# Will this change to a Trainium2 kernel pass its check?

The kernel runs 3 model parts in a row (whispd, granmoe, helium) on the 8 cores of one Trainium2 chip. It is written with Tile and Bass and kept as a source tree under src/, which a build step joins into one file. The check builds it, runs it in the instruction-level simulator with the race detector on, and compares the outputs with a reference. The source before the change passes.

## The change

~~~diff
--- a/src/schedule.py
+++ b/src/schedule.py
@@ -44,12 +44,9 @@
     cross_kv.turned(k, 0, index)
     cross_kv.lifted(k, 0)
     norms.first_gains(k)
+    qkv.seed(k)
+    biases.keys(k)
     norms.turn_in(k)
-    qkv.seed(k)
-    wait(k, k.pe, ("vec.values", 48))
-    for n in (0, 1):
-        biases.emit(k, n)
-        biases.copied(k, n)
     qkv.queries(k, index)
     qkv.keys(k, index)
     cross_kv.product_keys(k, 0, index)
@@ -60,9 +57,10 @@
     self_attn.scores(k)
     cross_kv.keys_copied(k, 0)
     self_attn.maxima(k)
-    consts.below_keys(k, 0, 6)
+    consts.below_keys(k, 0, 3)
     qkv.values(k, index)
     self_attn.rows(k)
+    biases.values(k)
     self_attn.shift(k)
     cross_kv.product_keys(k, 1, index)
     self_attn.mix(k)
@@ -84,11 +82,11 @@
         cross_kv.product_values(k, i, index)
         cross_kv.values_copied(k, i)
         if i == 2:
-            consts.below_keys(k, 6, 9)
+            consts.below_keys(k, 3, 7)
             out_proj.seed_x(k, index)
         if i == 3:
             cross_kv.piece(k, 0)
-            consts.below_keys(k, 9, 12)
+            consts.below_keys(k, 7, 12)
     norms.other_gains(k)
 def cross_attention(k, index):
     t = k.t
@@ -96,18 +94,18 @@
     cross_kv.product_values(k, 5, index)
     cross_q.seed(k)
     wait(k, k.pe, ("kv.vals", 5))
-    warm.spin(k, NORM, bank=3)
+    warm.spin(k, 6, bank=3)
     norms.before_cross(k)
     cross_kv.keys_copied(k, 5)
     cross_kv.values_copied(k, 5)
     cross_kv.piece(k, 1)
     cross_q.emit(k, index)
-    out_proj.seed_bias(k)
-    cross_attn.emit(k)
+    warm.spin(k, 8, bank=6)
+    cross_attn.emit(k, lambda: out_proj.seed_bias(k))
     cross_attn.finish(k)
     out_proj.gather(k, "heads2", t.mix_t2, t.mix_all2, ("cross.mix_t", 1))
     mlp.seed(k)
-    warm.spin(k, 18, bank=3)
+    warm.spin(k, 36, bank=3)
     granmoe_tokens.gain(k)
     fold.expert(k, 0, index)
     consts.emit_folds(k)
--- a/src/whispd/biases.py
+++ b/src/whispd/biases.py
@@ -2,19 +2,25 @@
 from src.common.matmul import row
 from src.common.order import wait
 from src.whispd.config import B_CK, B_CV, B_K, B_V, E
-def emit(k, n):
-    t, bank, ones = k.t, k.ps[(5, 6)[n]], k.t.ones
-    first_k, first_v = ((B_CK, B_CV), (B_K, B_V))[n]
-    for h in range(3):
-        at = E if h == 1 else 0
-        row(k.pe, bank[at : at + E, 192 + h : 193 + h], t.rows[0:1, first_k + h * E : first_k + h * E + E], ones[0:1, 0:1], opens=h < 2)
-    row(k.pe, bank[:, 0:192], ones[0:1, 0:128], t.rows[0:1, first_v : first_v + 192], opens=True).then_inc(k.sem("bias.pe"), 1)
-def copied(k, n):
-    t, bank = k.t, k.ps[(5, 6)[n]]
-    wait(k, k.dve, ("bias.pe", n + 1))
-    k.dve.tensor_copy(out=t.k_bias[0:E, n, 0:3:2], in_=bank[0:E, 192:195:2]).then_inc(k.sem("bias.dve"), 1)
-    k.dve.tensor_copy(out=t.k_bias[E : 2 * E, n, 1:2], in_=bank[E : 2 * E, 193:194]).then_inc(k.sem("bias.dve"), 1)
-    k.dve.tensor_copy(out=t.v_bias[:, n, :], in_=bank[:, 0:192]).then_inc(k.sem("bias.dve"), 1)
+def keys(k):
+    t, dve, bank = k.t, k.dve, k.ps[6]
+    for n, first in enumerate((B_CK, B_K)):
+        for h in range(3):
+            at, column = E if h == 1 else 0, 3 * n + h
+            last = row(k.pe, bank[at : at + E, column : column + 1], t.rows[0:1, first + h * E : first + h * E + E], t.ones[0:1, 0:1], opens=column < 2)
+    last.then_inc(k.sem("bias.pe"), 1)
+    wait(k, dve, ("bias.pe", 1))
+    by_head = bank[:, 0:6].rearrange("e (n h) -> e n h", n=2)
+    for some, heads in ((slice(0, E), slice(0, 3, 2)), (slice(E, 2 * E), slice(1, 2))):
+        dve.tensor_copy(out=t.k_bias[some, :, heads], in_=by_head[some, :, heads]).then_inc(k.sem("bias.dve"), 1)
+def values(k):
+    t, bank = k.t, k.ps[6]
+    wait(k, k.pe, ("vec.values", 48), ("bias.dve", 2))
+    for n, first in enumerate((B_CV, B_V)):
+        last = row(k.pe, bank[:, 192 * n : 192 * n + 192], t.ones[0:1, 0:128], t.rows[0:1, first : first + 192], opens=n == 0)
+    last.then_inc(k.sem("bias.pe"), 1)
+    wait(k, k.dve, ("bias.pe", 2))
+    k.dve.tensor_copy(out=t.v_bias[:].rearrange("p n v -> p (n v)"), in_=bank[:, 0:384]).then_inc(k.sem("bias.dve"), 1)
 def keys_out(k, out, bank, n, width, sem):
     t, dve = k.t, k.dve
     both = bank[0:E, 0 : 2 * width].rearrange("e (h r) -> e h r", h=2)
--- a/src/whispd/cross_attn.py
+++ b/src/whispd/cross_attn.py
@@ -1,5 +1,5 @@
 from concourse import mybir
-from src.common import exchange, softmax
+from src.common import exchange, softmax, warm
 from src.common.kinds import FREE
 from src.common.matmul import chain
 from src.common.order import wait
@@ -53,9 +53,13 @@
         last = chain(k.pe, k.ps[6][0:ROWS, h * WIDE : h * WIDE + WIDE], [(t.probs_c[:, h, i, :], values(t, i)[:, h, :])], opens=h == 0 and i == 0)
     if h == HEADS - 1:
         last.then_inc(k.sem("cross.pv"), 1)
-def emit(k):
+def emit(k, beside):
     for n in range(7):
         scores(k, n)
+        if n == 1:
+            beside()
+        if 1 < n < 6:
+            warm.spin(k, 4, bank=6)
     max_row(k, 0)
     row_copy(k, 0)
     shifted(k, 0, 0)
--- a/src/whispd/cross_kv.py
+++ b/src/whispd/cross_kv.py
@@ -24,7 +24,8 @@
     t, ps, mem_t = k.t, k.ps[5 + i % 2], k.t.mem_t[:, i % 2]
     if i == 0:
         need(k, k.pe, index, "wck.0")
-        wait(k, k.pe, ("bias.dve", 6))
+    if i == 1:
+        wait(k, k.pe, ("bias.dve", 3))
     wait(k, k.pe, ("kv.keys", max(2 * i - 2, 0)), ("kv.mem_t", i + 1))
     for n, (out, cols) in enumerate(pair_and_third(ps, 128)):
         last = chain(k.pe, out, [(t.wck[:, c, cols], mem_t[:, c, :]) for c in range(6)], opens=n == 0)
@@ -36,7 +37,7 @@
     wait(k, k.pe, ("kv.vals", max(i - 1, 0)))
     chain(k.pe, k.ps[VALUES[i]][:, 0:192], [(mem_t[:, c, :], t.wcv[:, c, :]) for c in range(6)], opens=True).then_inc(k.sem("kv.pv"), 1)
 def keys_copied(k, i):
-    wait(k, k.dve, ("kv.pk", i + 1), ("bias.dve", 3))
+    wait(k, k.dve, ("kv.pk", i + 1), ("bias.dve", 2))
     biases.keys_out(k, k.t.keys_c[0:E, i], k.ps[5 + i % 2], 0, 128, k.sem("kv.keys"))
 def values_copied(k, i):
     wait(k, k.act, ("kv.pv", i + 1))
--- a/src/whispd/qkv.py
+++ b/src/whispd/qkv.py
@@ -27,7 +27,7 @@
     k.act.copy(out=t.queries[0:E, 1, :], in_=bank[E : 2 * E, mine]).then_inc(act, 1)
 def keys(k, index):
     _products(k, index, 2, "wk", True)
-    wait(k, k.dve, ("qkv.pe", 2), ("bias.dve", 6))
+    wait(k, k.dve, ("qkv.pe", 2), ("bias.dve", 2))
     biases.keys_out(k, k.t.keys[0:E], k.ps[2], 1, 192, k.sem("qkv.dve"))
 def values(k, index):
     t, pe, bank = k.t, k.pe, k.ps[3]
--- a/src/whispd/self_attn.py
+++ b/src/whispd/self_attn.py
@@ -55,7 +55,7 @@
         for h in range(HEADS):
             last = chain(pe, ps[5][0:ROWS, h * WIDE : h * WIDE + WIDE], [(t.probs[:, j, h * 96 : h * 96 + 96], t.values[:, j, h, :])], opens=j == 0 and h == 0)
     last.then_inc(done, 1)
-    k.dve.wait_ge(done, 6)
+    wait(k, k.dve, ("self.pe", 6), ("bias.dve", 3))
     mixed = ps[5][0:ROWS, 0 : HEADS * WIDE].rearrange("q (h e) -> q h e", h=HEADS)
     softmax.divide(k.dve, t.mixed[:].rearrange("q (h e) -> q h e", h=HEADS), mixed, t.inverse[:], k.sem("self.dve"), 2, t.v_bias[0:ROWS, 1, :])
 def turned(k):
~~~

## Review

The diff reorders calls in src/schedule.py around the bias rows, warm spins and bank 6. This look asks in which order PE, DVE and the other engines receive their work.

~~~text
$ cat -n src/schedule.py | sed -n '1,80p'
1	from src.common import consts, exchange, stream, tables, vectors, warm
2	from src.common.order import wait
3	from src.granmoe import combine, experts, fold
4	from src.granmoe import loads as granmoe_loads
5	from src.granmoe import tokens as granmoe_tokens
6	from src.helium import attend, cache, output
7	from src.helium import loads as helium_loads
8	from src.helium import qkv as helium_qkv
9	from src.helium import tokens as helium_tokens
10	from src.whispd import biases, cross_attn, cross_kv, cross_q, handover, loads, mlp, norms, out_proj, qkv, self_attn
11	NORM = 18
12	def emit(k):
13	    early, late = granmoe_loads.weights(k)
14	    every = loads.weights(k) + early + helium_loads.caches(k) + late + helium_loads.weights(k)
15	    index = {load.name: i for i, load in enumerate(every)}
16	    enter(k, every)
17	    whispd(k, index)
18	    granmoe(k, index)
19	    helium(k, index)
20	    settle(k)
21	def enter(k, every):
22	    stream.issue(k, every, 0, 1)
23	    vectors.fetch(k, k.sp, "gain", loads.group(k, "gain"))
24	    stream.issue(k, every, 1)
25	    tables.logs(k)
26	    k.locate()
27	    vectors.fetch(k, k.pool, "keys", loads.group(k, "keys"))
28	    consts.emit(k)
29	    vectors.fetch(k, k.pool, "values", loads.group(k, "values"))
30	    exchange.meet(k)
31	    for name in ("cross", "mlp"):
32	        vectors.fetch(k, k.pool, name, loads.group(k, name))
33	    vectors.fetch(k, k.pool, "granmoe", granmoe_loads.vectors(k))
34	    vectors.fetch(k, k.pool, "helium", helium_loads.vectors(k))
35	def whispd(k, index):
36	    self_attention(k, index)
37	    cross_attention(k, index)
38	    feed_forward(k, index)
39	def self_attention(k, index):
40	    t = k.t
41	    wait(k, k.pe, ("consts.pool", 1), ("consts.dve", 2))
42	    norms.statistics(k, index)
43	    norms.normalize(k)
44	    cross_kv.turned(k, 0, index)
45	    cross_kv.lifted(k, 0)
46	    norms.first_gains(k)
47	    norms.turn_in(k)
48	    qkv.seed(k)
49	    wait(k, k.pe, ("vec.values", 48))
50	    for n in (0, 1):
51	        biases.emit(k, n)
52	        biases.copied(k, n)
53	    qkv.queries(k, index)
54	    qkv.keys(k, index)
55	    cross_kv.product_keys(k, 0, index)
56	    cross_kv.product_values(k, 0, index)
57	    cross_kv.values_copied(k, 0)
58	    cross_kv.turned(k, 1, index)
59	    cross_kv.lifted(k, 1)
60	    self_attn.scores(k)
61	    cross_kv.keys_copied(k, 0)
62	    self_attn.maxima(k)
63	    consts.below_keys(k, 0, 6)
64	    qkv.values(k, index)
65	    self_attn.rows(k)
66	    self_attn.shift(k)
67	    cross_kv.product_keys(k, 1, index)
68	    self_attn.mix(k)
69	    cross_kv.turned(k, 2, index)
70	    cross_kv.lifted(k, 2)
71	    cross_kv.product_values(k, 1, index)
72	    cross_kv.values_copied(k, 1)
73	    self_attn.turned(k)
74	    cross_kv.keys_copied(k, 1)
75	    out_proj.gather(k, "heads", t.mix_t, t.mix_all, ("self.dve", 7))
76	    source_tiles(k, index)
77	    out_proj.project(k, "heads", index, "wo", 2, t.mix_all)
78	def source_tiles(k, index):
79	    for i in range(2, 5):
80	        cross_kv.turned(k, i + 1, index)
~~~

The schedule has queries, keys and product_keys 0 after the bias rows on PE, and maxima, qkv.values and rows before the new biases.values. Product_keys and product_values are in the hunk of src/whispd/cross_kv.py. Which banks do they and turned use, with which waits, and on which engines?

~~~text
$ cat -n src/whispd/cross_kv.py | sed -n '1,60p'
1	from src.common import exchange
2	from src.common.matmul import chain
3	from src.common.order import wait
4	from src.common.stream import need
5	from src.common.transpose import turn
6	from src.whispd import biases
7	from src.whispd.config import E, HEADS, WIDE
8	from src.whispd.qkv import pair_and_third
9	OWN = 6
10	PIECES = ((0, 4), (4, 6))
11	VALUES = (3, 2, 3, 2, 3, 7)
12	def values(t, i):
13	    return t.values_c[:, i, 0 : HEADS * WIDE].rearrange("p (h e) -> p h e", h=HEADS)
14	def turned(k, i, index):
15	    t = k.t
16	    need(k, k.pe, index, f"mem.{(0, 1, 1, 3, 3, 3)[i]}")
17	    wait(k, k.pe, ("kv.mem_t", i))
18	    turn(k.pe, [(k.pb[7][:, c * 128 : c * 128 + 128], t.mem[:, i, c:768:6]) for c in range(6)], t.ident).then_inc(k.sem("kv.turned"), 1)
19	def lifted(k, i):
20	    t = k.t
21	    wait(k, k.act, ("kv.turned", i + 1), ("kv.pv", max(i - 1, 0)))
22	    k.act.copy(out=t.mem_t[:, i % 2], in_=k.pb[7][:, 0:768].rearrange("p (c r) -> p c r", c=6)).then_inc(k.sem("kv.mem_t"), 1)
23	def product_keys(k, i, index):
24	    t, ps, mem_t = k.t, k.ps[5 + i % 2], k.t.mem_t[:, i % 2]
25	    if i == 0:
26	        need(k, k.pe, index, "wck.0")
27	        wait(k, k.pe, ("bias.dve", 6))
28	    wait(k, k.pe, ("kv.keys", max(2 * i - 2, 0)), ("kv.mem_t", i + 1))
29	    for n, (out, cols) in enumerate(pair_and_third(ps, 128)):
30	        last = chain(k.pe, out, [(t.wck[:, c, cols], mem_t[:, c, :]) for c in range(6)], opens=n == 0)
31	    last.then_inc(k.sem("kv.pk"), 1)
32	def product_values(k, i, index):
33	    t, mem_t = k.t, k.t.mem_t[:, i % 2]
34	    if i == 0:
35	        need(k, k.pe, index, "wcv.0")
36	    wait(k, k.pe, ("kv.vals", max(i - 1, 0)))
37	    chain(k.pe, k.ps[VALUES[i]][:, 0:192], [(mem_t[:, c, :], t.wcv[:, c, :]) for c in range(6)], opens=True).then_inc(k.sem("kv.pv"), 1)
38	def keys_copied(k, i):
39	    wait(k, k.dve, ("kv.pk", i + 1), ("bias.dve", 3))
40	    biases.keys_out(k, k.t.keys_c[0:E, i], k.ps[5 + i % 2], 0, 128, k.sem("kv.keys"))
41	def values_copied(k, i):
42	    wait(k, k.act, ("kv.pv", i + 1))
43	    by_head = k.ps[VALUES[i]][:, 0:192].rearrange("r (h e) -> r h e", h=HEADS)
44	    k.act.copy(out=values(k.t, i)[:, :, 0:E], in_=by_head).then_inc(k.sem("kv.vals"), 1)
45	def piece(k, n):
46	    t, (lo, hi) = k.t, PIECES[n]
47	    wait(k, k.pool, ("kv.keys", 2 * hi), ("kv.vals", hi))
48	    flat = lambda ap: ap.rearrange("p i h e -> p (i h e)")
49	    exchange.across_halves(k, f"kv.in{n}", [
50	        (flat(t.keys_c[0:E, OWN + lo : OWN + hi]), flat(t.keys_c[0:E, lo:hi])),
51	        tuple(t.values_c[:, a + lo : a + hi].rearrange("p i w -> p (i w)") for a in (OWN, 0)),
52	    ])
~~~

The schedule runs norms.turn_in, qkv.seed and qkv.keys around the moved bias rows. The question for src/whispd/qkv.py, a file in the diff: which vectors do seed, queries and keys wait for, and which banks do they write?

~~~text
$ cat -n src/whispd/qkv.py | sed -n '1,60p'
1	from src.common.kinds import ds
2	from src.common.matmul import chain, row
3	from src.common.order import wait
4	from src.common.stream import need
5	from src.whispd import biases
6	from src.whispd.config import B_Q, E, ROWS
7	def pair_and_third(bank, n):
8	    return ((bank[:, 0:n], slice(0, 2 * E)), (bank[0:E, n : 2 * n], slice(2 * E, 3 * E)))
9	def seed(k):
10	    wait(k, k.pe, ("vec.keys", 48))
11	    for i, (out, cols) in enumerate(pair_and_third(k.ps[4], 192)):
12	        row(k.pe, out, k.t.rows[0:1, B_Q + cols.start : B_Q + cols.stop], k.t.ones[0:1, 0:192], opens=i == 0)
13	def _products(k, index, bank, name, opens):
14	    t, pe = k.t, k.pe
15	    need(k, pe, index, name + ".0")
16	    for i, (out, cols) in enumerate(pair_and_third(k.ps[bank], 192)):
17	        last = chain(pe, out, [(getattr(t, name)[:, c, cols], t.h_t[:, c, :]) for c in range(6)], opens=opens and i == 0)
18	    last.then_inc(k.sem("qkv.pe"), 1)
19	def queries(k, index):
20	    t, act, bank = k.t, k.sem("qkv.act"), k.ps[4]
21	    wait(k, k.pe, ("ln_a.lo", 3), ("ln_a.hi", 3))
22	    _products(k, index, 4, "wq", False)
23	    k.act.wait_ge(k.sem("qkv.pe"), 1)
24	    mine = ds(k.at.act_rows, 96)
25	    both = bank[0:E, 0:384].rearrange("e (h q) -> e h q", h=2)
26	    k.act.copy(out=t.queries[0:E, 0:3:2, :], in_=both[:, :, mine]).then_inc(act, 1)
27	    k.act.copy(out=t.queries[0:E, 1, :], in_=bank[E : 2 * E, mine]).then_inc(act, 1)
28	def keys(k, index):
29	    _products(k, index, 2, "wk", True)
30	    wait(k, k.dve, ("qkv.pe", 2), ("bias.dve", 6))
31	    biases.keys_out(k, k.t.keys[0:E], k.ps[2], 1, 192, k.sem("qkv.dve"))
32	def values(k, index):
33	    t, pe, bank = k.t, k.pe, k.ps[3]
34	    need(k, pe, index, "wv.0")
35	    wait(k, pe, ("kv.vals", 1))
36	    for j in range(2):
37	        last = chain(pe, bank[0:ROWS, j * 192 : j * 192 + 192], [(t.h_t[:, c, j * 96 : j * 96 + 96], t.wv[:, c, :]) for c in range(6)], opens=j == 0)
38	    last.then_inc(k.sem("qkv.pe"), 1)
39	    k.act.wait_ge(k.sem("qkv.pe"), 3)
40	    k.act.copy(out=t.values[:, :, :, 0:E], in_=bank[0:ROWS, 0:384].rearrange("r (j h e) -> r j h e", j=2, h=3)).then_inc(k.sem("qkv.act"), 1)
~~~

The values of qkv wait for kv.vals 1, and seed waits for vec.keys 48 and opens bank 4. Two of the warm.spin lines that the diff adds name bank 6. What does spin in src/common/warm.py write, and with which waits?

~~~text
$ cat -n src/common/warm.py | sed -n '1,30p'
1	def spin(k, count, bank=7):
2	    for _ in range(count):
3	        k.pe.matmul(k.ps[bank][:, 0:128], lhsT=k.t.ident[:], rhs=k.t.ident[:], start=True, stop=True, skip_group_check=True)
~~~

The cross_kv lines put product_keys 5 in bank 6 (5 + 5 % 2), with product 1 there too. Which banks does src/whispd/cross_attn.py read and write, and what orders PE behind the DVE copy of bank 6 when the new spins sit between the scores?

~~~text
$ cat -n src/whispd/cross_attn.py | sed -n '1,80p'
1	from concourse import mybir
2	from src.common import exchange, softmax
3	from src.common.kinds import FREE
4	from src.common.matmul import chain
5	from src.common.order import wait
6	from src.common.transpose import turn
7	from src.whispd.config import E, HEADS, ROWS, SCALE, TILES, WIDE
8	from src.whispd.cross_kv import values
9	ROUNDS = 3
10	ORDER = ((0, 0), (0, 1), (1, 0), (1, 1), (0, 2), (1, 2), (2, 0), (2, 1), (2, 2))
11	RING = 2
12	SHIFTED = (5, 7)
13	def scores(k, n):
14	    t, (h, j) = k.t, ORDER[n]
15	    bank = k.ps[2 + n % RING]
16	    if n < ORDER.index((0, j)) + 1:
17	        wait(k, k.pe, *(((("cq.act", 2), ("kv.keys", 8), ("consts.below", 12)), (("kv.keys", 12),), ())[j]))
18	        if j:
19	            exchange.landed(k, k.pe, f"kv.in{j - 1}", 2 * exchange.EACH)
20	    if n >= RING:
21	        wait(k, k.pe, ("cross.max", n - RING + 1))
22	    chain(k.pe, bank[0:ROWS, :].rearrange("q (i r) -> q i r", i=4), [(t.queries_c[:, h, :], t.keys_c[:, 4 * j : 4 * j + 4, h, :])], opens=True).then_inc(k.sem("cross.s"), 1)
23	    k.dve.wait_ge(k.sem("cross.s"), n + 1)
24	    at = ROUNDS * h + j
25	    softmax.negated_max(k.dve, t.neg9[:, at : at + 1], bank[0:ROWS, :]).then_inc(k.sem("cross.max"), 1)
26	    if j == ROUNDS - 1:
27	        k.dve.wait_ge(k.sem("cross.max"), n + 1)
28	        k.dve.tensor_reduce(out=t.neg[:, h : h + 1], in_=t.neg9[:, 3 * h : 3 * h + 3], axis=FREE, op=mybir.AluOpType.min).then_inc(k.sem("cross.min"), 1)
29	def max_row(k, h):
30	    t = k.t
31	    wait(k, k.pe, ("cross.min", h + 1), ("cross.row", h))
32	    src = k.ps[4][E : E + 1, h * 96 : h * 96 + 96]
33	    softmax.max_row(k.pe, src, t.neg[:, h : h + 1], t.ident).then_inc(k.sem("cross.r"), 1)
34	def row_copy(k, h):
35	    k.act.wait_ge(k.sem("cross.r"), h + 1)
36	    k.act.copy(out=k.t.queries_c[E : E + 1, h, :], in_=k.ps[4][E : E + 1, h * 96 : h * 96 + 96]).then_inc(k.sem("cross.row"), 1)
37	def shifted(k, h, j):
38	    t, u = k.t, ROUNDS * h + j
39	    bank = k.ps[SHIFTED[u % 2]]
40	    wait(k, k.pe, ("cross.exp", u - 1) if u >= 2 else ("kv.vals", 6))
41	    wait(k, k.pe, ("cross.row", h + 1))
42	    for i in range(4):
43	        last = k.pe.matmul(bank[:, i * 96 : i * 96 + 96], lhsT=t.keys_c[:, 4 * j + i, h, :], rhs=t.queries_c[:, h, :], start=i == 0, stop=True, skip_group_check=True)
44	    last.then_inc(k.sem("cross.st"), 1)
45	    k.act.wait_ge(k.sem("cross.st"), u + 1)
46	    out = t.probs_c[:, h, 4 * j : 4 * j + 4, :]
47	    softmax.weights(k.act, out, bank[:, 0:384].rearrange("r (i q) -> r i q", i=4), SCALE).then_inc(k.sem("cross.exp"), 1)
48	def mix(k, h):
49	    t = k.t
50	    for i in range(TILES):
51	        if i % 4 == 0:
52	            wait(k, k.pe, ("cross.exp", ROUNDS * h + i // 4 + 1))
53	        last = chain(k.pe, k.ps[6][0:ROWS, h * WIDE : h * WIDE + WIDE], [(t.probs_c[:, h, i, :], values(t, i)[:, h, :])], opens=h == 0 and i == 0)
54	    if h == HEADS - 1:
55	        last.then_inc(k.sem("cross.pv"), 1)
56	def emit(k):
57	    for n in range(7):
58	        scores(k, n)
59	    max_row(k, 0)
60	    row_copy(k, 0)
61	    shifted(k, 0, 0)
62	    scores(k, 7)
63	    max_row(k, 1)
64	    row_copy(k, 1)
65	    shifted(k, 0, 1)
66	    scores(k, 8)
67	    shifted(k, 0, 2)
68	    shifted(k, 1, 0)
69	    mix(k, 0)
70	    shifted(k, 1, 1)
71	    shifted(k, 1, 2)
72	    max_row(k, 2)
73	    row_copy(k, 2)
74	    mix(k, 1)
75	    for j in range(ROUNDS):
76	        shifted(k, 2, j)
77	    mix(k, 2)
78	def finish(k):
79	    t = k.t
80	    wait(k, k.dve, ("cross.pv", 1))
~~~

Qkv.seed now opens bank 4 before norms.turn_in, and biases.keys writes bank 6 before it. The question for src/whispd: which lines name a PSUM bank or one of its views, and who uses 4 and 6 near those places?

~~~text
$ grep -rnE 'ps\[|pb\[|bank=|k\.ps|k\.pb|def below_keys|"bias\.|B_K|B_CK|B_V|B_CV' src/whispd
src/whispd/cross_attn.py:15:    bank = k.ps[2 + n % RING]
src/whispd/cross_attn.py:32:    src = k.ps[4][E : E + 1, h * 96 : h * 96 + 96]
src/whispd/cross_attn.py:36:    k.act.copy(out=k.t.queries_c[E : E + 1, h, :], in_=k.ps[4][E : E + 1, h * 96 : h * 96 + 96]).then_inc(k.sem("cross.row"), 1)
src/whispd/cross_attn.py:39:    bank = k.ps[SHIFTED[u % 2]]
src/whispd/cross_attn.py:53:        last = chain(k.pe, k.ps[6][0:ROWS, h * WIDE : h * WIDE + WIDE], [(t.probs_c[:, h, i, :], values(t, i)[:, h, :])], opens=h == 0 and i == 0)
src/whispd/cross_attn.py:81:    mixed = k.ps[6][0:ROWS, 0 : HEADS * WIDE].rearrange("q (h e) -> q h e", h=HEADS)
src/whispd/cross_attn.py:84:    turn(k.pe, [(k.pb[2][0:32, j * 96 : j * 96 + 96], t.mixed[:, j:192:6]) for j in range(6)], t.ident).then_inc(k.sem("cross.turned"), 1)
src/whispd/cross_attn.py:86:    k.dve.tensor_copy(out=t.mix_t2[:], in_=k.pb[2][0:32, 0:576]).then_inc(k.sem("cross.mix_t"), 1)
src/whispd/cross_q.py:9:    for i, (out, cols) in enumerate(pair_and_third(k.ps[4], 96)):
src/whispd/cross_q.py:12:    t, ps = k.t, k.ps[4]
src/whispd/cross_q.py:21:    k.act.copy(out=t.queries_c[0:E, 0:3:2, :], in_=ps[0:E, 0:192].rearrange("e (h q) -> e h q", h=2)).then_inc(k.sem("cq.act"), 1)
src/whispd/cross_q.py:22:    k.act.copy(out=t.queries_c[0:E, 1, :], in_=ps[E : 2 * E, 0:96]).then_inc(k.sem("cq.act"), 1)
src/whispd/cross_kv.py:18:    turn(k.pe, [(k.pb[7][:, c * 128 : c * 128 + 128], t.mem[:, i, c:768:6]) for c in range(6)], t.ident).then_inc(k.sem("kv.turned"), 1)
src/whispd/cross_kv.py:22:    k.act.copy(out=t.mem_t[:, i % 2], in_=k.pb[7][:, 0:768].rearrange("p (c r) -> p c r", c=6)).then_inc(k.sem("kv.mem_t"), 1)
src/whispd/cross_kv.py:24:    t, ps, mem_t = k.t, k.ps[5 + i % 2], k.t.mem_t[:, i % 2]
src/whispd/cross_kv.py:27:        wait(k, k.pe, ("bias.dve", 6))
src/whispd/cross_kv.py:37:    chain(k.pe, k.ps[VALUES[i]][:, 0:192], [(mem_t[:, c, :], t.wcv[:, c, :]) for c in range(6)], opens=True).then_inc(k.sem("kv.pv"), 1)
src/whispd/cross_kv.py:39:    wait(k, k.dve, ("kv.pk", i + 1), ("bias.dve", 3))
src/whispd/cross_kv.py:40:    biases.keys_out(k, k.t.keys_c[0:E, i], k.ps[5 + i % 2], 0, 128, k.sem("kv.keys"))
src/whispd/cross_kv.py:43:    by_head = k.ps[VALUES[i]][:, 0:192].rearrange("r (h e) -> r h e", h=HEADS)
src/whispd/handover.py:23:    warm.spin(k, 14, bank=4)
src/whispd/handover.py:27:        chain(k.pe, k.ps[2 + bank][0:OWN, 0 : hi - lo], [(t.fold24[:], t.slices[:, lo:hi])], opens=True).then_inc(k.sem("hand.pe"), 1)
src/whispd/handover.py:29:    k.act.copy(out=t.own[:, 0:512], in_=k.ps[2][0:OWN, :]).then_inc(k.sem("hand.act"), 1)
src/whispd/handover.py:31:    k.dve.tensor_copy(out=t.own[:, 512:768], in_=k.ps[3][0:OWN, 0:256]).then_inc(k.sem("hand.dve"), 1)
src/whispd/config.py:5:B_Q, B_K, B_V, B_CQ, B_CK, B_CV = (192 * i for i in range(6))
src/whispd/mlp.py:14:        row(k.pe, k.ps[6 + bank][0:ROWS, 0 : hi - lo], t.quarter[0:1, 0:96], t.rows[0:1, B_DOWN + lo : B_DOWN + hi], opens=True)
src/whispd/mlp.py:16:    return k.ps[4 + m // 3][:, m % 3 * 96 : m % 3 * 96 + 96]
src/whispd/mlp.py:31:        k.act.activation(out=t.hid_t[:, 3 * i : 3 * i + 3, :], in_=k.ps[4 + i][:, 0:288].rearrange("f (m q) -> f m q", m=3), func=FN.Gelu_apprx_tanh).then_inc(k.sem("mlp.act"), 1)
src/whispd/mlp.py:35:        k.act.mul(k.t.quarter_x[:, lo:hi], k.ps[bank][0:ROWS, 0 : hi - lo], 0.25).then_inc(k.sem("mlp.quarter"), 1)
src/whispd/mlp.py:43:            last = chain(k.pe, k.ps[6 + bank][0:ROWS, 0 : hi - lo], [(t.hid_t[:, m, :], t.wdown[:, m, lo:hi])])
src/whispd/mlp.py:47:        k.dve.tensor_tensor(out=t.part[:, lo:hi], in0=k.ps[6 + bank][0:ROWS, 0 : hi - lo], in1=t.quarter_x[:, lo:hi], op=ADD).then_inc(k.sem("mlp.part"), 1)
src/whispd/biases.py:4:from src.whispd.config import B_CK, B_CV, B_K, B_V, E
src/whispd/biases.py:6:    t, bank, ones = k.t, k.ps[(5, 6)[n]], k.t.ones
src/whispd/biases.py:7:    first_k, first_v = ((B_CK, B_CV), (B_K, B_V))[n]
src/whispd/biases.py:11:    row(k.pe, bank[:, 0:192], ones[0:1, 0:128], t.rows[0:1, first_v : first_v + 192], opens=True).then_inc(k.sem("bias.pe"), 1)
src/whispd/biases.py:13:    t, bank = k.t, k.ps[(5, 6)[n]]
src/whispd/biases.py:14:    wait(k, k.dve, ("bias.pe", n + 1))
src/whispd/biases.py:15:    k.dve.tensor_copy(out=t.k_bias[0:E, n, 0:3:2], in_=bank[0:E, 192:195:2]).then_inc(k.sem("bias.dve"), 1)
src/whispd/biases.py:16:    k.dve.tensor_copy(out=t.k_bias[E : 2 * E, n, 1:2], in_=bank[E : 2 * E, 193:194]).then_inc(k.sem("bias.dve"), 1)
src/whispd/biases.py:17:    k.dve.tensor_copy(out=t.v_bias[:, n, :], in_=bank[:, 0:192]).then_inc(k.sem("bias.dve"), 1)
(69 lines in all)
~~~

In cross_attn, ORDER[1] is (0, 1), so scores 1 waits for kv.keys 12 before the spins of 2 to 5, but the eight spins in bank 6 stand before scores 0. Does anything in src/whispd/cross_q.py make PE wait for the DVE copy of keys_copied 5 from bank 6?

~~~text
$ cat -n src/whispd/cross_q.py | sed -n '1,30p'
1	from src.common.matmul import chain, row
2	from src.common.order import wait
3	from src.common.prenorm import ORDER, ready
4	from src.common.stream import need
5	from src.whispd.config import B_CQ, E
6	from src.whispd.qkv import pair_and_third
7	def seed(k):
8	    wait(k, k.pe, ("vec.cross", 48), ("self.dve", 7))
9	    for i, (out, cols) in enumerate(pair_and_third(k.ps[4], 96)):
10	        row(k.pe, out, k.t.rows[0:1, B_CQ + cols.start : B_CQ + cols.stop], k.t.ones[0:1, 0:96], opens=i == 0)
11	def emit(k, index):
12	    t, ps = k.t, k.ps[4]
13	    need(k, k.pe, index, "wcq.0")
14	    for out, cols in pair_and_third(ps, 96):
15	        for c in ORDER:
16	            if cols.start == 0:
17	                ready(k, k.pe, "ln_c", c)
18	            last = chain(k.pe, out, [(t.wcq[:, c, cols], t.h_t[:, c, 0:96])])
19	    last.then_inc(k.sem("cq.pe"), 1)
20	    k.act.wait_ge(k.sem("cq.pe"), 1)
21	    k.act.copy(out=t.queries_c[0:E, 0:3:2, :], in_=ps[0:E, 0:192].rearrange("e (h q) -> e h q", h=2)).then_inc(k.sem("cq.act"), 1)
22	    k.act.copy(out=t.queries_c[0:E, 1, :], in_=ps[E : 2 * E, 0:96]).then_inc(k.sem("cq.act"), 1)
~~~

This look asks, from the calls norms.turn_in and norms.before_cross in src/schedule.py, which banks the norms use, what they wait for, and whether their last write follows or precedes keys_copied 5 on DVE.

~~~text
$ cat -n src/whispd/norms.py | sed -n '1,80p'
1	from src.common import prenorm
2	from src.common.order import wait
3	from src.common.stream import need
4	from src.whispd import config as c
5	from src.whispd.out_proj import residual
6	def _of(k, first):
7	    return k.t.gains[:, first : first + 6]
8	def _tiles(k):
9	    return [[(k.t.x[:, i, lo : lo + 384], lo, []) for lo in (0, 384)] for i in range(2)]
10	def statistics(k, index):
11	    need(k, k.dve, index, "x")
12	    prenorm.statistics(k, "ln_a", _tiles(k))
13	def normalize(k):
14	    prenorm.normalize(k, "ln_a", _tiles(k))
15	def first_gains(k):
16	    t = k.t
17	    k.dve.wait_ge(k.sem("vec.gain"), 32)
18	    k.dve.tensor_copy(out=t.gains[:, 0:12], in_=t.gains_in[:, 0:12]).then_inc(k.sem("gains.dve"), 1)
19	def turn_in(k):
20	    t = k.t
21	    k.dve.wait_ge(k.sem("gains.dve"), 1)
22	    k.act.wait_ge(k.sem("gains.dve"), 1)
23	    ready = [[("ln_a.dve", 8 + 2 * i), ("consts.pool", 1)] for i in range(2)]
24	    prenorm.transposed(k, "ln_a", 2, _of(k, c.GAIN_A), _of(k, c.BIAS_A), 2, t.h_t, ready)
25	def other_gains(k):
26	    wait(k, k.dve, ("vec.cross", 48), ("vec.mlp", 80))
27	    k.dve.tensor_copy(out=k.t.gains[:, 12:36], in_=k.t.gains_in[:, 12:36]).then_inc(k.sem("gains.dve"), 1)
28	    k.dve.wait_ge(k.sem("gains.dve"), 2)
29	    k.act.wait_ge(k.sem("gains.dve"), 2)
30	def before_cross(k):
31	    prenorm.residual(k, "ln_c", residual(k, "heads"), _of(k, c.GAIN_C), _of(k, c.BIAS_C), 2, k.t.h_t[:, :, 0:96])
32	def before_mlp(k):
33	    prenorm.residual(k, "ln_m", residual(k, "heads2"), _of(k, c.GAIN_M), _of(k, c.BIAS_M), 2, k.t.h_t[:, :, 0:96])
~~~

Cross_q.emit makes PE wait for wcq.0 and the ln_c marks, and on those lines for no kv.keys. Where do product_keys 5, before_cross, keys_copied 5 and the moved seed_bias stand in the rest of src/schedule.py?

~~~text
$ cat -n src/schedule.py | sed -n '78,130p'
78	def source_tiles(k, index):
79	    for i in range(2, 5):
80	        cross_kv.turned(k, i + 1, index)
81	        cross_kv.lifted(k, i + 1)
82	        cross_kv.product_keys(k, i, index)
83	        cross_kv.keys_copied(k, i)
84	        cross_kv.product_values(k, i, index)
85	        cross_kv.values_copied(k, i)
86	        if i == 2:
87	            consts.below_keys(k, 6, 9)
88	            out_proj.seed_x(k, index)
89	        if i == 3:
90	            cross_kv.piece(k, 0)
91	            consts.below_keys(k, 9, 12)
92	    norms.other_gains(k)
93	def cross_attention(k, index):
94	    t = k.t
95	    cross_kv.product_keys(k, 5, index)
96	    cross_kv.product_values(k, 5, index)
97	    cross_q.seed(k)
98	    wait(k, k.pe, ("kv.vals", 5))
99	    warm.spin(k, NORM, bank=3)
100	    norms.before_cross(k)
101	    cross_kv.keys_copied(k, 5)
102	    cross_kv.values_copied(k, 5)
103	    cross_kv.piece(k, 1)
104	    cross_q.emit(k, index)
105	    out_proj.seed_bias(k)
106	    cross_attn.emit(k)
107	    cross_attn.finish(k)
108	    out_proj.gather(k, "heads2", t.mix_t2, t.mix_all2, ("cross.mix_t", 1))
109	    mlp.seed(k)
110	    warm.spin(k, 18, bank=3)
111	    granmoe_tokens.gain(k)
112	    fold.expert(k, 0, index)
113	    consts.emit_folds(k)
114	    cache.rotation(k)
115	    out_proj.project(k, "heads2", index, "wco", 6, t.mix_all2)
116	def feed_forward(k, index):
117	    warm.spin(k, NORM, bank=3)
118	    norms.before_mlp(k)
119	    tables.gelu(k)
120	    mlp.up(k, index)
121	    mlp.quarter(k)
122	    tables.logs(k)
123	    mlp.down(k, index)
124	    handover.scatter(k)
125	    fold.expert(k, 1, index)
126	    handover.emit(k)
127	def granmoe(k, index):
128	    cache.zeros(k)
129	    exchange.blank_elsewhere(k, k.t.y0_rest, k.t.y1, k.t.y2)
130	    for n in range(3):
~~~

Cross_q imports ready from src/common/prenorm.py, and norms.before_cross calls prenorm.residual there. Which engine increments the ln_c marks that PE waits for, and which banks do transposed and residual write around the early seed of bank 4?

~~~text
$ cat -n src/common/prenorm.py | sed -n '1,80p'
1	from src.common.kinds import ADD, FN, MUL, SUB
2	from src.common.order import wait
3	from src.common.transpose import turn
4	EPS = 1e-5
5	def statistics(k, name, tiles):
6	    t, d = k.t, k.sem(name + ".dve")
7	    for i, tile in enumerate(tiles):
8	        for j, (src, _, waits) in enumerate(tile):
9	            wait(k, k.dve, *waits)
10	            k.dve.bn_stats(out=t.ln_stats[:, i, j, :], in_=src).then_inc(d, 1)
11	        k.dve.wait_ge(d, 3 * i + 2)
12	        k.dve.bn_aggr(out=t.ln_mean[:, i, :], in_=t.ln_stats[:, i].rearrange("p a b -> p (a b)")).then_inc(d, 1)
13	        rstd(k, name, i)
14	def rstd(k, name, i):
15	    t, a = k.t, k.sem(name + ".act")
16	    wait(k, k.act, (name + ".dve", 3 * i + 3))
17	    k.act.activation(out=t.ln_rstd[:, i : i + 1], in_=t.ln_mean[:, i, 1:2], func=FN.Ln, bias=EPS).then_inc(a, 1)
18	    k.act.wait_ge(a, 2 * i + 1)
19	    k.act.activation(out=t.ln_rstd[:, i : i + 1], in_=t.ln_rstd[:, i : i + 1], func=FN.Exp, scale=-0.5).then_inc(a, 1)
20	def normalize(k, name, tiles):
21	    t, d = k.t, k.sem(name + ".dve")
22	    for i, tile in enumerate(tiles):
23	        k.dve.wait_ge(k.sem(name + ".act"), 2 * i + 2)
24	        for src, first, _ in tile:
25	            xn = t.xn[:, i, first : first + src.shape[-1]]
26	            k.dve.tensor_scalar(out=xn, in0=src, scalar1=t.ln_mean[:, i, 0:1], scalar2=t.ln_rstd[:, i : i + 1], op0=SUB, op1=MUL).then_inc(d, 1)
27	def normalize_banks(k, name, tile):
28	    t, d = k.t, k.sem(name + ".dve")
29	    (one, _, _), (two, first, _) = tile
30	    k.dve.wait_ge(k.sem(name + ".act"), 2)
31	    k.dve.scalar_tensor_tensor(out=t.ln_shift[:], in0=t.ln_mean[:, 0, 0:1], scalar=-1.0, in1=t.ln_rstd[:, 0:1], op0=MUL, op1=MUL).then_inc(d, 1)
32	    k.dve.tensor_scalar(out=t.xn[:, 0, 0:first], in0=one, scalar1=t.ln_mean[:, 0, 0:1], scalar2=t.ln_rstd[:, 0:1], op0=SUB, op1=MUL).then_inc(d, 1)
33	    wait(k, k.act, (name + ".dve", 4))
34	    k.act.activation(out=t.xn[:, 0, first:768], in_=two, func=FN.Identity, scale=t.ln_rstd[:, 0:1], bias=t.ln_shift[:, 0:1]).then_inc(k.sem(name + ".act"), 1)
35	def transposed(k, name, m, gain, bias, bank, out, ready_at):
36	    t, rows = k.t, 96 * m
37	    for i in range(m):
38	        wait(k, k.pe, *ready_at[i])
39	        for part in (0, 1):
40	            dst = k.pb[bank + part]
41	            last = turn(k.pe, [(dst[:, c * rows + i * 96 : c * rows + i * 96 + 96], t.xn[:, i, 3 * part + c : 768 : 6]) for c in range(3)], t.ident)
42	            if i == m - 1:
43	                last.then_inc(k.sem(name + ".pe"), 1)
44	    k.dve.wait_ge(k.sem(name + ".pe"), 1)
45	    for c in range(3):
46	        src = k.pb[bank][:, c * rows : (c + 1) * rows]
47	        k.dve.tensor_scalar(out=out[:, c, :], in0=src, scalar1=gain[:, c : c + 1], scalar2=bias[:, c : c + 1], op0=MUL, op1=ADD).then_inc(k.sem(name + ".lo"), 1)
48	    k.act.wait_ge(k.sem(name + ".pe"), 2)
49	    for c in range(3, 6):
50	        src = k.pb[bank + 1][:, (c - 3) * rows : (c - 2) * rows]
51	        k.act.activation(out=out[:, c, :], in_=src, func=FN.Identity, scale=gain[:, c : c + 1], bias=bias[:, c : c + 1]).then_inc(k.sem(name + ".hi"), 1)
52	def residual(k, name, tile, gain, bias, bank, out):
53	    statistics(k, name, [tile])
54	    normalize_banks(k, name, tile)
55	    transposed(k, name, 1, gain, bias, bank, out, [[(name + ".dve", 5), (name + ".act", 3)]])
56	ORDER = (0, 3, 1, 4, 2, 5)
57	def ready(k, engine, name, c):
58	    engine.wait_ge(k.sem(name + (".lo" if c < 3 else ".hi")), c % 3 + 1)
~~~

The diff also hands out_proj.seed_bias to cross_attn.emit and runs it after scores 1. This look asks in src/whispd/out_proj.py which banks seed_bias writes and what the later projections wait for.

~~~text
$ grep -rnE . src/whispd/out_proj.py
1:from src.common import exchange
2:from src.common.kinds import ds
3:from src.common.matmul import chain, row
4:from src.common.order import wait
5:from src.common.stream import need
6:from src.whispd.config import B_CO, B_O, ROWS
7:HALVES = ((0, 0, 512), (1, 512, 768))
8:def seed_x(k, index):
9:    need(k, k.pe, index, "x")
10:    wait(k, k.pe, ("vec.values", 48))
11:    x = k.t.x[:].rearrange("q p d -> q (p d)")
12:    for bank, lo, hi in HALVES:
13:        out = k.ps[bank][0:ROWS, 0 : hi - lo]
14:        chain(k.pe, out, [(k.t.ident[0:ROWS, 0:ROWS], x[:, ds(k.at.pe_half + lo, hi - lo)])], opens=True)
15:        row(k.pe, out, k.t.ones[0:1, 0:96], k.t.rows[0:1, B_O + lo : B_O + hi])
16:def seed_bias(k):
17:    wait(k, k.pe, ("vec.mlp", 80), ("ln_c.dve", 5), ("ln_c.act", 3))
18:    for bank, lo, hi in HALVES:
19:        row(k.pe, k.ps[bank][0:ROWS, 0 : hi - lo], k.t.ones[0:1, 0:96], k.t.rows[0:1, B_CO + lo : B_CO + hi])
20:def gather(k, name, src, out, after):
21:    wait(k, k.pool, after)
22:    exchange.within_half(k, name, lambda g, member: (out[32 * g : 32 * g + 32].rearrange("p j q -> p (j q)"), src[:]))
23:def project(k, name, index, weights, pieces, mixed):
24:    w = getattr(k.t, weights)
25:    for i in range(max(pieces - 3, 0), pieces):
26:        need(k, k.pe, index, f"{weights}.{i}")
27:    exchange.landed(k, k.pe, name, exchange.WITHIN)
28:    for bank, lo, hi in HALVES:
29:        chain(k.pe, k.ps[bank][0:ROWS, 0 : hi - lo], [(mixed[:, j, :], w[:, j, lo:hi]) for j in range(6)]).then_inc(k.sem(name + ".pe"), 1)
30:def residual(k, name):
31:    return [(k.ps[bank][0:ROWS, 0 : hi - lo], lo, [(name + ".pe", bank + 1)]) for bank, lo, hi in HALVES]
~~~

Prenorm lines 44 to 51 put the ln_c.lo marks on DVE ahead of keys_copied 5, and seed_bias keeps to banks 0 and 1. Where over src/ is kv.keys waited for, which lines name wcq, does keys_out read the bank, what does the wait helper do, and which rows do the groups keys and values hold?

~~~text
$ grep -rnE 'kv\.keys|wcq|bias\.dve|def wait|def need|both\[|both = |in_=both|in0=both|wait_ge\(k\.sem\(name\), |"keys":|"values":|"keys"|"values"|B_CK|def below_keys|consts\.below' src
src/schedule.py:27:    vectors.fetch(k, k.pool, "keys", loads.group(k, "keys"))
src/schedule.py:29:    vectors.fetch(k, k.pool, "values", loads.group(k, "values"))
src/schedule.py:54:    qkv.keys(k, index)
src/schedule.py:61:    cross_kv.keys_copied(k, 0)
src/schedule.py:63:    consts.below_keys(k, 0, 6)
src/schedule.py:74:    cross_kv.keys_copied(k, 1)
src/schedule.py:83:        cross_kv.keys_copied(k, i)
src/schedule.py:87:            consts.below_keys(k, 6, 9)
src/schedule.py:91:            consts.below_keys(k, 9, 12)
src/schedule.py:101:    cross_kv.keys_copied(k, 5)
src/common/stream.py:12:            k.sp.wait_ge(k.sem(name), count)
src/common/stream.py:19:def need(k, engine, index, name):
src/common/order.py:1:def wait(k, engine, *conditions):
src/common/order.py:3:        engine.wait_ge(k.sem(name), count)
src/common/consts.py:25:def below_keys(k, lo, hi):
src/common/consts.py:26:    k.dve.memset(k.t.keys_c[64:128, lo:hi], 1.0).then_inc(k.sem("consts.below"), hi - lo)
src/common/exchange.py:31:    engine.wait_ge(k.sem(name), count)
src/whispd/cross_attn.py:17:        wait(k, k.pe, *(((("cq.act", 2), ("kv.keys", 8), ("consts.below", 12)), (("kv.keys", 12),), ())[j]))
src/whispd/cross_q.py:13:    need(k, k.pe, index, "wcq.0")
src/whispd/cross_q.py:18:            last = chain(k.pe, out, [(t.wcq[:, c, cols], t.h_t[:, c, 0:96])])
src/whispd/cross_kv.py:27:        wait(k, k.pe, ("bias.dve", 6))
src/whispd/cross_kv.py:28:    wait(k, k.pe, ("kv.keys", max(2 * i - 2, 0)), ("kv.mem_t", i + 1))
src/whispd/cross_kv.py:39:    wait(k, k.dve, ("kv.pk", i + 1), ("bias.dve", 3))
src/whispd/cross_kv.py:40:    biases.keys_out(k, k.t.keys_c[0:E, i], k.ps[5 + i % 2], 0, 128, k.sem("kv.keys"))
src/whispd/cross_kv.py:47:    wait(k, k.pool, ("kv.keys", 2 * hi), ("kv.vals", hi))
src/whispd/config.py:5:B_Q, B_K, B_V, B_CQ, B_CK, B_CV = (192 * i for i in range(6))
src/whispd/biases.py:4:from src.whispd.config import B_CK, B_CV, B_K, B_V, E
src/whispd/biases.py:7:    first_k, first_v = ((B_CK, B_CV), (B_K, B_V))[n]
src/whispd/biases.py:15:    k.dve.tensor_copy(out=t.k_bias[0:E, n, 0:3:2], in_=bank[0:E, 192:195:2]).then_inc(k.sem("bias.dve"), 1)
src/whispd/biases.py:16:    k.dve.tensor_copy(out=t.k_bias[E : 2 * E, n, 1:2], in_=bank[E : 2 * E, 193:194]).then_inc(k.sem("bias.dve"), 1)
src/whispd/biases.py:17:    k.dve.tensor_copy(out=t.v_bias[:, n, :], in_=bank[:, 0:192]).then_inc(k.sem("bias.dve"), 1)
src/whispd/biases.py:20:    both = bank[0:E, 0 : 2 * width].rearrange("e (h r) -> e h r", h=2)
src/whispd/biases.py:22:    dve.tensor_tensor(out=out[:, 0:3:2, :], in0=both, in1=wide, op=ADD).then_inc(sem, 1)
src/whispd/plan.py:12:    ("wcq", [128, 6, 192], BF16),
src/whispd/plan.py:36:    ("keys", [128, 3, 192], BF16),
src/whispd/plan.py:37:    ("values", [96, 2, 3, 65], BF16),
src/whispd/self_attn.py:29:    wait(k, pe, ("kv.keys", 2), ("self.dve", 2))
src/whispd/loads.py:5:ROWS = {"b_q": c.B_Q, "b_k": c.B_K, "b_v": c.B_V, "b_o": c.B_O, "b_ck": c.B_CK, "b_cv": c.B_CV, "b_cq": c.B_CQ, "b_co": c.B_CO, "b_up": c.B_UP, "b_down": c.B_DOWN}
src/whispd/loads.py:13:    "keys": ("b_q", "b_ck", "b_k"),
src/whispd/loads.py:14:    "values": ("b_cv", "b_v", "b_o"),
(45 lines in all)
~~~

No PE wait for kv.keys 12 precedes the eight new spins: over src the PE waits for it stand at cross_kv.py:28 (at most 8), self_attn.py:29 (2) and cross_attn.py:17. keys_out takes its source from the bank on DVE; loads.py:13 puts b_ck and b_k in keys. Still open: whether a load wait for wcq.0 indirectly orders that copy. Does the race detector report bank 6?

## Verdict

1. The change moves the bias rows, splits their copies, delays seed_bias and adds spins in bank 6.
2. Bias keys: qkv.seed waits for vec.keys 48 first, and loads.py:13 has b_ck and b_k in that group. Values wait for vec.values 48 and bias.dve 2; product_keys 1 waits for bias.dve 3. Product 0 uses bank 5, where no bias row now lies. Closed.
3. Early seed: it opens bank 4; turn_in uses banks 2 and 3 (norms.py:24). Closed.
4. seed_bias stays in banks 0 and 1, with its own waits (out_proj.py:16-19); scores use 2 and 3. Closed.
5. Spins between scores 2 to 5 follow scores 1, which waits on PE for kv.keys 12 (cross_attn.py:17). Closed.
6. The risk that weighs most: product_keys 5 fills bank 6 (cross_kv.py:24), and keys_copied 5 reads it on DVE, after before_cross. Before, PE next wrote bank 6 in mix, behind kv.keys 12. Now warm.spin(k, 8, bank=6) writes columns 0 to 127 after cross_q.emit. PE has waited there for ln_c.lo and ln_c.hi, of which DVE raises the first ahead of that copy and ACT raises the second without waiting for it (prenorm.py:44-51), and for wcq.0. warm.py:1-3 has no wait. PE waits for kv.keys 12 only at scores 1. The write and the DVE read are unordered. The internals of need were not read; that wcq.0 depends on this copy is unlikely.

Forecast: data race.

## The check

~~~text
tile_stack_whispd_granmoe_helium.py: 46 modules, 1616 lines
E   concourse.bass_interp.WorkerRaceCondition: Worker process crashed during simulation: 2 (exit code 1), 3 (exit code 1), 4 (exit code 1), 6 (exit code 1), 7 (exit code 1)
E   Worker 2 raised bass_rust.PsumBankConflict: PSUM bank conflict (core 1): PE WRITE(banks) and the earlier DVE READ(banks) both use PSUM bank 6, partitions 0-31, and nothing orders them: the earlier instruction is DVE instruction #62 and engine PE is only synchronized with DVE instructions through #61. Two engines may not access one 2048-byte PSUM bank within the same 32-partition quadrant at the same time, reads included and whether or not their bytes overlap (here partitions 0-63 on DVE and 0-127 on PE): the bank is one single-ported RAM per partition and the hardware does not arbitrate. On trn2 the NEFF runs to completion and NRT reports TRAINIUM_NC_ERROR_TYPE_PSUM_COLLISION (NRT_EXEC_COMPLETED_WITH_ERR, code 1004), a colliding read can return corrupted data and a colliding Activation or DVE write is mostly dropped; measured for every pairing of a PE write, an Activation read or write and a DVE read or write in one block, clean across quadrants and across banks. Order the two with a semaphore wait, or put them on different banks. (neuron-cc's scheduler fences such pairs, in a pa
E   Prior Instruction I-5037 : DVE TensorTensor wait:S[bias.dve]>=2 out=[dt.bfloat16@timed_kernel/keys_c_138_set+1920:[[4608, 64], [256, 2], [1, 128]]] in=[dt.float32@banks_set+3072:[[4096, 64], [1, 256]], dt.float32@timed_kernel/k_bias_118_set:[[6, 64], [2, 2], [0, 128]]] op=AluOpType.add  update:S[kv.keys]++1 layer=timed_kernel
E   Current Instruction I-6603 :  PE Matmult out=[dt.float32@banks_set+3072:[[4096, 128], [1, 128]]] in=[dt.bfloat16@timed_kernel/ident_94_set:[[128, 128], [1, 128]], dt.bfloat16@timed_kernel/ident_94_set:[[128, 128], [1, 128]]] start_tensor_calc=True stop_tensor_calc=True tile_size=(128, 128) tile_position=(0, 0)  layer=timed_kernel
E   Prior READ AP: PhysicalAccessPattern(ap=[[4096, 64], [1, 256]], offset=3072, dtype=dt.float32, dynamic_ap_info=None, memref='banks', memsetref='banks_set', shape_register=None, bass_ap=None)
E   Current WRITE AP: PhysicalAccessPattern(ap=[[4096, 128], [1, 128]], offset=3072, dtype=dt.float32, dynamic_ap_info=None, memref='banks', memsetref='banks_set', shape_register=None, bass_ap=None)
E   Prior Instruction Traceback:
E     File "test_sim_stack_whispd_granmoe_helium.py", line 1161, in test_tile_stack_whispd_granmoe_helium
E       _rtest()
E     File "test_sim_stack_whispd_granmoe_helium.py", line 867, in test_tile_stack_whispd_granmoe_helium
E       _ret = tile_stack_whispd_granmoe_helium_kernel(tc, ins, outs)
E     File "src/main.py:19, in tile_stack_whispd_granmoe_helium_kernel
E       schedule__emit(k)
E     File "src/schedule.py:17, in schedule__emit
E       schedule__whispd(k, index)
E     File "src/schedule.py:37, in schedule__whispd
E       schedule__cross_attention(k, index)
E     File "src/schedule.py:99, in schedule__cross_attention
E       whispd_cross_kv__keys_copied(k, 5)
E     File "src/whispd/cross_kv.py:41, in whispd_cross_kv__keys_copied
E       whispd_biases__keys_out(k, k.t.keys_c[0:whispd_config__E, i], k.ps[5 + i % 2], 0, 128, k.sem("kv.keys"))
E     File "src/whispd/biases.py:28, in whispd_biases__keys_out
E       dve.tensor_tensor(out=out[:, 0:3:2, :], in0=both, in1=wide, op=common_kinds__ADD).then_inc(sem, 1)
E   Current Instruction Traceback:
E     File "test_sim_stack_whispd_granmoe_helium.py", line 1161, in test_tile_stack_whispd_granmoe_helium
E       _rtest()
E     File "test_sim_stack_whispd_granmoe_helium.py", line 867, in test_tile_stack_whispd_granmoe_helium
E       _ret = tile_stack_whispd_granmoe_helium_kernel(tc, ins, outs)
E     File "src/main.py:19, in tile_stack_whispd_granmoe_helium_kernel
E       schedule__emit(k)
E     File "src/schedule.py:17, in schedule__emit
E       schedule__whispd(k, index)
E     File "src/schedule.py:37, in schedule__whispd
E       schedule__cross_attention(k, index)
E     File "src/schedule.py:103, in schedule__cross_attention
E       common_warm__spin(k, 8, bank=6)
E     File "src/common/warm.py:3, in common_warm__spin
E       k.pe.matmul(k.ps[bank][:, 0:128], lhsT=k.t.ident[:], rhs=k.t.ident[:], start=True, stop=True, skip_group_check=True)
E   (The other workers' errors are in this exception's `raised`, and on stderr.)
1 failed
~~~

## Finding the cause

The check named bank 6: the DVE read of keys_copied 5 and the first new spin. Every PE access after the ln_c marks in bank 3 is already ordered behind the ACT read of that bank. Does the kernel pass when the eight spins use bank 3?

The message names PSUM bank 6: the PE matmul of warm.spin(k, 8, bank=6), src/schedule.py:103, against the DVE read in keys_out for keys_copied 5, which increments kv.keys. PE had synchronized with DVE through #61, and the read is #62. In cross_q.emit PE waits for ln_c.lo 3 and ln_c.hi 3; the DVE marks precede the copy in program order, so they do not cover it. The first PE wait for kv.keys 12 comes in scores 1, after the spins. The added spin line set it off. Bank 3 is free there: PE has waited for kv.vals 5, and for ln_c.hi 3, which ACT raises after its three reads of bank 3; scores 1 later opens that bank afresh on PE.

~~~diff
--- a/src/schedule.py
+++ b/src/schedule.py
@@ -100,7 +100,7 @@
     cross_kv.values_copied(k, 5)
     cross_kv.piece(k, 1)
     cross_q.emit(k, index)
-    warm.spin(k, 8, bank=6)
+    warm.spin(k, 8, bank=3)
     cross_attn.emit(k, lambda: out_proj.seed_bias(k))
     cross_attn.finish(k)
     out_proj.gather(k, "heads2", t.mix_t2, t.mix_all2, ("cross.mix_t", 1))
~~~

The kernel likely passes: the eight spins keep their place and add no wait, and bank 3 has no reader outstanding there. The spins inside cross_attn.emit stay in bank 6, behind kv.keys 12 in scores 1. An unseen fault later in the program remains possible, since the run stopped here.

~~~text
tile_stack_whispd_granmoe_helium.py: 46 modules, 1616 lines
Relative error of output 0 in the simulator: 4.685e-03
Relative error of output 1 in the simulator: 5.064e-03
Relative error of output 2 in the simulator: 6.052e-03
1 passed
~~~

## Why

In src/schedule.py the change put warm.spin(k, 8, bank=6) after cross_q.emit. The check reported a PsumBankConflict: the PE matmul of that spin wrote bank 6, and nothing ordered it behind the DVE read in keys_out for keys_copied 5, which increments kv.keys. In cross_q.emit PE waits for ln_c.lo, which DVE raises before that read, and for ln_c.hi, which ACT raises without waiting for it. PE waits for kv.keys 12 in scores 1, after those spins. With only that line changed to bank=3 the kernel passed.

In the source before the change and in the version that passed, PE's first write to bank 6 after product_keys 5 came behind the kv.keys 12 wait in scores 1; in the failing version it came ahead of it.

Read before the verdict: src/schedule.py:1-80, src/whispd/cross_kv.py:1-60, src/whispd/qkv.py:1-60, src/common/warm.py:1-30, src/whispd/cross_attn.py:1-80, src/whispd/cross_q.py:1-30, src/whispd/norms.py:1-80, src/schedule.py:78-130, src/common/prenorm.py:1-80.
